# Will this change to a Trainium2 kernel pass its check?

The kernel runs 3 model parts in a row (internlm, longf, tinymoe) on the 8 cores of one Trainium2 chip. It is written with Tile and Bass and kept as a source tree under src/, which a build step joins into one file. The check builds it, runs it in the instruction-level simulator with the race detector on, and compares the outputs with a reference. The source before the change passes.

## The change

~~~diff
--- a/src/internlm/attend.py
+++ b/src/internlm/attend.py
@@ -37,7 +37,7 @@
     softmax.turned(k, u, where(k, u)[2], where(k, u)[4], k.nc.scalar)
 def mix_pe(k, u):
     i = ORDER[u // GROUP]
-    free = [(k.s.ve, i + 1), (k.s.me, u) if u else (k.s.gp, 3)]
+    free = [(k.s.ve, i + 1), *([(k.s.me, u)] if u else [])]
     softmax.mix_pe(k, u, k.bank[7][:, 0:128], [k.t.v[:, j] for j in range(i + 1)], free)
 def mixed_dve(k, u):
     i, g = ORDER[u // GROUP], u % GROUP
--- a/src/internlm/output.py
+++ b/src/internlm/output.py
@@ -2,20 +2,18 @@
 from src.internlm.config import BLOCKS, CHUNKS, FIRST, MIX0_IN, MIX_IN, OWN, UNITS, block
 def next_bank(k, b):
     return k.bank[5 + b][:, 0:128]
-def next_pe(k, j, free):
+def next_pe(k, j, b, free):
     pe, t, s = k.nc.tensor, k.t, k.s
-    k.stream.wait(pe, "xo", "wo_next", "wo_rest")
-    for b in range(2):
-        pe.wait_ge(*free[b])
-        pe.matmul(next_bank(k, b), block(t.xo[:, j], b), t.ident, start=True, stop=False, skip_group_check=True)
-    pe.wait_ge(getattr(s, f"x1t{j}"), MIX_IN)
-    for b in range(2):
-        accumulate(pe, next_bank(k, b), ((block(t.wo[:, c], b), t.mixT[:, j, c // 2, c % 2]) for c in range(CHUNKS)), new=False).then_inc(s.ob, 1)
-def next_dve(k, j, n):
-    dve, s = k.nc.vector, k.s
-    for b in range(2):
-        dve.wait_ge(s.ob, 2 * n + b + 1)
-        dve.tensor_copy(k.t.yT[:, j, b], next_bank(k, b)).then_inc(s.yb0, 1)
+    if j == b == 0:
+        k.stream.wait(pe, "xo", "wo_next", "wo_rest")
+    pe.wait_ge(*free)
+    pe.matmul(next_bank(k, b), block(t.xo[:, j], b), t.ident, start=True, stop=False, skip_group_check=True)
+    if b == 0:
+        pe.wait_ge(getattr(s, f"x1t{j}"), MIX_IN)
+    accumulate(pe, next_bank(k, b), ((block(t.wo[:, c], b), t.mixT[:, j, c // 2, c % 2]) for c in range(CHUNKS)), new=False).then_inc(s.ob, 1)
+def next_dve(k, j, b):
+    k.nc.vector.wait_ge(k.s.ob, 2 * j + b + 1)
+    k.nc.vector.tensor_copy(k.t.yT[:, j, b], next_bank(k, b)).then_inc(k.s.yb0, 1)
 def rest_block(k, b):
     return k.bank[1][:, 256 * (b - 2) : 256 * (b - 1)]
 def rest_begin_pe(k):
--- a/src/internlm/plan.py
+++ b/src/internlm/plan.py
@@ -32,10 +32,11 @@
         if h == 0:
             load("x1", rows_of_x(k, 1))
     load("wq", half(t.wq, "w_q", 0), half(t.wq, "w_q", 1))
+    load("x2", rows_of_x(k, 2))
+    by_tile = lambda n: ins["internlm_" + n].rearrange("(i p) e -> p i e", p=128)
+    load("turn", (t.cs[:, 0], by_tile("cos")), (t.cs[:, 1], by_tile("sin")))
 def load_more(k):
-    by_tile = lambda n: k.ins["internlm_" + n].rearrange("(i p) e -> p i e", p=128)
-    k.stream.load("turn", (k.t.cs[:, 0], by_tile("cos")), (k.t.cs[:, 1], by_tile("sin")))
-    for i in range(2, TILES):
+    for i in range(3, TILES):
         k.stream.load(f"x{i}", rows_of_x(k, i))
 def load_output(k):
     t, x, w = k.t, k.ins["internlm_x"], k.ins["internlm_w_o"].rearrange("(c p) n -> p c n", p=128)
--- a/src/longf/attend.py
+++ b/src/longf/attend.py
@@ -31,7 +31,7 @@
     return k.bank[7 - 4 * (u % 2)][0:64, 0:128]
 def mix_pe(k, u):
     t, h, n = where(u)
-    free = [(k.s.me, max(u - 1, FIRST_UNIT))]
+    free = [(k.s.gp, 3)] if u == FIRST_UNIT else [(k.s.me, max(u - 1, FIRST_UNIT))]
     softmax.mix_pe(k, u, mix_bank(k, u), [k.t.vv[:, j, 64 * h : 64 * h + 64] for j in range(n // 128)], free)
 def mixed_dve(k, u):
     t, h, n = where(u)
--- a/src/longf/handover.py
+++ b/src/longf/handover.py
@@ -2,16 +2,16 @@
 from src.common.routes import IDS, order, rank
 from src.internlm.config import tile_of
 from src.longf.config import HALO, LOCAL_TILE, LOCAL_TOKEN, MATES, PARTS, X_IN, X_OUT
-def block(k, arm, j, b, n):
+def block(k, arm, j, b):
     g, t, s, me = k.nc.gpsimd, k.t, k.s, rank(arm)
-    g.wait_ge(s.yb0, n + 1)
+    g.wait_ge(s.yb0, 2 * j + b + 1)
     l, m, lo = LOCAL_TILE[me // MATES][tile_of(me // MATES, j)], me % MATES, 64 * (me % 2)
     part = (t.lx[lo : lo + 64, l, 4 + m // 2], t.yT[0:64, j, b], lo) if b else (t.lx[:, l, m], t.yT[:, j, b], 0)
     send_all(g, arm, {peer: [part] for peer in order(me)[::2]}, getattr(s, f"x2r{l}{b}"), s.x2s)
-def halo(k, arm):
+def halo(k, arm, n):
     g, t, s, me = k.nc.gpsimd, k.t, k.s, rank(arm)
-    g.wait_ge(s.ld, 1)
-    g.wait_ge(s.la, 1)
+    g.wait_ge(s.ld, n)
+    g.wait_ge(s.la, n)
     inner = [(t.kk[:, 0, 256:384], t.kk[:, 0, 128:256], 0), (t.kk[0:64, 1, 256:384], t.kk[0:64, 1, 128:256], 0), (t.vv[:, 2], t.vv[:, 1], 0)]
     send_all(g, arm, {me ^ 4: inner}, s.x2h, s.x2hs)
 def own(k, arm):
--- a/src/longf/plan.py
+++ b/src/longf/plan.py
@@ -17,21 +17,21 @@
 LOCAL = "lk lq ld la xl wj lo st pr rs ct xb xf xt xv up ge dn dc dd zz yb".split()
 REMOTE = [*(f"x2r{l}{b}" for l in range(2) for b in range(2)), "x2h", *(f"x{n}{r}" for n in ("3r", "4b") for r in range(4)), "x4r", "y1r"]
 SENT = ["x2s", "x2hs", "x3s", "x4s", "x4bs", "y1s"]
-def load_heads(k):
+def heads(k):
+    loads = []
     for dst, n in ((k.t.wk2, "w_k"), (k.t.wq2, "w_q"), (k.t.wv2, "w_v")):
         rows = k.ins["longf_" + n].rearrange("(m r) n -> r m n", r=QUARTER)
-        ends = [(dst[64 * a : 64 * a + 64, 4:6], rows[128:QUARTER, a::2]) for a in range(2)]
-        k.stream.load("heads_" + n, (dst[:, 0:4], rows[0:128]), *ends)
+        parts = [(dst[:, 0:4], rows[0:128]), *((dst[64 * a : 64 * a + 64, 4:6], rows[128:QUARTER, a::2]) for a in range(2))]
+        loads += [(j, *part) for j, part in zip(k.stream.book("heads_" + n, len(parts)), parts)]
+    return loads
+def load_small(k):
+    row = lambda n, lo, hi: k.ins["longf_" + n][lo:hi].unsqueeze(0)
     parts = ((B_V, "b_v", 0, 192), (B_Q, "b_q", 0, 192), (B_K, "b_k", 0, 128), (B_3 + 64, "b_k", 128, 192))
-    k.stream.load("biases", *((k.t.rows[64:65, at : at + hi - lo], k.ins["longf_" + n][lo:hi].unsqueeze(0)) for at, n, lo, hi in parts))
-def load_small(k):
-    t, ins = k.t, k.ins
-    row = lambda n, lo, hi: ins["longf_" + n][lo:hi].unsqueeze(0)
-    half = lambda n, h: row(n, HALF * h, HALF * h + HALF).to_broadcast([64, HALF])
-    k.stream.load("bo", (t.rows[0:1, 768:1536], row("b_o", 0, 768)))
-    k.stream.load("vec", *((t.vec[64 * h : 64 * h + 64, j], half(n, h)) for j, n in enumerate(("g_a", "b_a", "g_m", "b_m")) for h in range(2)))
-    k.stream.load("bup", (t.rows[0:1, 0:768], row("b_up", 0, 768)))
-    k.stream.load("bdown", (t.rows[32:33, 0:768], row("b_down", 0, 768)))
+    k.stream.load("biases", *((k.t.rows[64:65, at : at + hi - lo], row(n, lo, hi)) for at, n, lo, hi in parts))
+    for name, n, part, at in (("bo", "b_o", 0, 768), ("bup", "b_up", 0, 0), ("bdown", "b_down", 32, 0)):
+        k.stream.load(name, (k.t.rows[part : part + 1, at : at + 768], row(n, 0, 768)))
+    both = lambda n: k.ins["longf_" + n].rearrange("(h n) -> h n", h=2).unsqueeze(1).to_broadcast([2, 64, HALF])
+    k.stream.load("vec", *((k.t.vec[:, j], both(n)) for j, n in enumerate(("g_a", "b_a", "g_m", "b_m"))))
 def load_rows(k, name, dst, source):
     src = k.ins["longf_" + source].rearrange("(c p) n -> p c n", p=128)
     k.stream.load(name, *((dst[:, c], src[:, c]) for c in range(6)), cut=SHORT)
--- a/src/longf/project.py
+++ b/src/longf/project.py
@@ -1,15 +1,14 @@
 from src.common.matmul import accumulate
 from src.common.types import ACT, ALU
 from src.longf.config import B_3, B_K, B_Q, B_V, CHUNKS, PARTS, SCALE, X_IN
-ORDER = (1, 0)
 KBANK, QBANK = (5, 2), (6, 3)
 def join_pool(k):
     g, t = k.nc.gpsimd, k.t
     k.stream.wait(g, "heads_w_q", "heads_w_k")
     for n, w in enumerate((t.wq2, t.wk2)):
         g.tensor_copy(t.w3[:, :, 64 * n : 64 * n + 64], w[:, :, 128:192]).then_inc(k.s.wj, 1)
-def pe(k, n, free):
-    pe, t, s, l = k.nc.tensor, k.t, k.s, ORDER[n]
+def pe(k, n, l, free):
+    pe, t, s = k.nc.tensor, k.t, k.s
     if n == 0:
         k.stream.wait(pe, "heads_w_k", "heads_w_q", "heads_w_v", "biases")
         pe.wait_ge(s.wj, 2)
@@ -29,15 +28,15 @@
     last.then_inc(s.lk, 1)
     accumulate(pe, qacc[:, 0:128], ((t.wq2[:, c, 0:128], x[c]) for c in range(CHUNKS)), new=False)
     accumulate(pe, qacc[:, 128:320], ((x[c], t.wv2[:, c]) for c in range(CHUNKS)), new=False).then_inc(s.lq, 1)
-def dve(k, n):
-    dve, t, l, acc = k.nc.vector, k.t, ORDER[n], k.bank[KBANK[n]]
+def dve(k, n, l):
+    dve, t, acc = k.nc.vector, k.t, k.bank[KBANK[n]]
     here = slice(128 * l, 128 * l + 128)
     dve.wait_ge(k.s.lk, n + 1)
     dve.tensor_copy(t.kk[:, 0, here], acc[:, 0:128])
     dve.tensor_copy(t.kk[0:64, 1, here], acc[64:128, 128:256])
     dve.tensor_scalar(t.q[0:64, 1, here], acc[0:64, 128:256], SCALE, None, ALU.mult).then_inc(k.s.ld, 1)
-def act(k, n):
-    a, t, l, acc = k.nc.scalar, k.t, ORDER[n], k.bank[QBANK[n]]
+def act(k, n, l):
+    a, t, acc = k.nc.scalar, k.t, k.bank[QBANK[n]]
     a.wait_ge(k.s.lq, n + 1)
     a.activation(t.q[:, 0, 128 * l : 128 * l + 128], acc[:, 0:128], ACT.Copy, scale=SCALE)
     a.copy(t.vv[:, l], acc[:, 128:320]).then_inc(k.s.la, 1)
--- a/src/order/attention.py
+++ b/src/order/attention.py
@@ -12,13 +12,16 @@
         (first if rank(arm) < MATES else second)(k)
 def sp(k):
     plan.load(k)
-    mplan.load_small(k)
+    k.here = k.nc.sync.partition_id() == 0
     plan.load_more(k)
     plan.load_output(k)
-    k.here = k.nc.sync.partition_id() == 0
-    lplan.load_heads(k)
     plan.load_rest(k)
-    mplan.load_pieces(k, 0, 2)
+    heads_left = lplan.heads(k)
+    for n in range(6):
+        mplan.load_parts(k, 0, n, n + 1)
+        for part in heads_left[3 * n // 2 : 3 * (n + 1) // 2]:
+            k.stream.start(*part)
+    mplan.load_small(k)
     lplan.load_small(k)
 def pe(k):
     warm.ones_pe(k, 8, 6)
@@ -31,12 +34,10 @@
     project.pe(k, 0, 8, 16, ("wk", "wv"))
     project.pe(k, 1, 0, 16, ("wk", "wv"))
     project.pe(k, 0, 0, 16, ("wq",))
-    gates.pe(k)
     turn.pe(k, 2)
     project.pe(k, 1, 0, 16, ("wq",))
-    project.pe(k, 2, 0, 3)
+    project.pe(k, 2, 0, 8)
     heads.pe(k, 0)
-    project.pe(k, 2, 3, 8)
     turn.pe(k, 3)
     project.pe(k, 2, 8, 9)
     heads.pe(k, 1)
@@ -55,64 +56,67 @@
     project.pe(k, 3, 9, 12)
     attend.scores_pe(k, 2)
     attend.scores_pe(k, 3)
+    project.pe(k, 3, 12, 16)
     turn.pe(k, 4)
-    project.pe(k, 3, 12, 16)
-    project.pe(k, 4, 0, 4)
     attend.turn_pe(k, 2)
-    project.pe(k, 4, 4, 6)
+    project.pe(k, 4, 0, 2)
     attend.turn_pe(k, 3)
     attend.mix_pe(k, 2)
     heads.pe(k, 3)
+    project.pe(k, 4, 2, 6)
     attend.mix_pe(k, 3)
-    project.pe(k, 4, 6, 8)
     attend.scores_pe(k, 4)
     attend.scores_pe(k, 5)
-    project.pe(k, 4, 8, 10)
+    project.pe(k, 4, 6, 11)
     attend.scores_pe(k, 6)
     attend.scores_pe(k, 7)
-    project.pe(k, 4, 10, 12)
     attend.turn_pe(k, 4)
-    project.pe(k, 4, 12, 14)
+    project.pe(k, 4, 11, 14)
     attend.turn_pe(k, 5)
     attend.mix_pe(k, 4)
     project.pe(k, 4, 14, 16)
     attend.mix_pe(k, 5)
-    attend.turn_pe(k, 6)
-    attend.turn_pe(k, 7)
-    attend.mix_pe(k, 6)
-    attend.mix_pe(k, 7)
     by_half(k, k.nc.tensor, first_pe, second_pe)
 def first_pe(k):
     s = k.s
-    output.next_pe(k, 1, [(s.ex, 6), (s.ex, 6)])
-    heads.pe(k, 4)
-    output.next_pe(k, 0, [(s.yb0, 1), (s.yb0, 2)])
-    attend.scores_pe(k, 8)
-    attend.scores_pe(k, 9)
-    attend.turn_pe(k, 8)
-    lproject.pe(k, 0, (s.yb0, 4))
-    attend.mix_pe(k, 8)
-    attend.turn_pe(k, 9)
-    attend.mix_pe(k, 9)
-    lproject.pe(k, 1, (s.ex, 10))
-def second_pe(k):
-    s = k.s
+    for b in range(2):
+        output.next_pe(k, 0, b, (s.ex, 6))
+    for u in (6, 7):
+        attend.turn_pe(k, u)
+        attend.mix_pe(k, u)
     heads.pe(k, 4)
     attend.scores_pe(k, 8)
     attend.scores_pe(k, 9)
-    output.next_pe(k, 0, [(s.ex, 6), (s.ex, 6)])
+    for b in range(2):
+        output.next_pe(k, 1, b, (s.yb0, b + 1))
     attend.turn_pe(k, 8)
+    attend.mix_pe(k, 8)
     attend.turn_pe(k, 9)
+    lproject.pe(k, 0, 0, (s.yb0, 4))
+    attend.mix_pe(k, 9)
+    lproject.pe(k, 1, 1, (s.ex, 10))
+def second_pe(k):
+    s = k.s
+    for u in (6, 7):
+        attend.turn_pe(k, u)
+        attend.mix_pe(k, u)
+    heads.pe(k, 4)
+    attend.scores_pe(k, 8)
+    attend.scores_pe(k, 9)
+    output.next_pe(k, 0, 0, (s.ex, 6))
+    attend.turn_pe(k, 8)
     attend.mix_pe(k, 8)
+    output.next_pe(k, 0, 1, (s.ex, 6))
+    attend.turn_pe(k, 9)
     attend.mix_pe(k, 9)
-    lproject.pe(k, 0, (s.yb0, 2))
-    output.next_pe(k, 1, [(s.ld, 1), (s.la, 1)])
-    lproject.pe(k, 1, (s.ex, 10))
+    lproject.pe(k, 0, 1, (s.yb0, 2))
+    output.next_pe(k, 1, 0, (s.ld, 1))
+    output.next_pe(k, 1, 1, (s.la, 1))
+    lproject.pe(k, 1, 0, (s.ex, 10))
 def act(k):
     k.nc.scalar.preload_act_table_set("natural_log_exp_and_others")
     for i in range(3):
         norm.act(k, i)
-    gates.act(k)
     project.value_act(k, 0)
     norm.act(k, 3)
     heads.act(k, 0)
@@ -147,13 +151,17 @@
     attend.exp_act(k, 9)
     attend.turned_act(k, 8)
     attend.turned_act(k, 9)
-    for n in range(2):
-        lproject.act(k, n)
+    by_half(k, k.nc.scalar, first_act, second_act)
+def first_act(k):
+    lproject.act(k, 0, 0)
+    lproject.act(k, 1, 1)
+def second_act(k):
+    lproject.act(k, 0, 1)
+    lproject.act(k, 1, 0)
 def dve(k):
     for i in range(2):
         for b in range(2):
             turn.dve(k, i, b)
-    gates.diagonal_dve(k)
     project.products_dve(k, 0)
     turn.dve(k, 2, 0)
     turn.dve(k, 2, 1)
@@ -169,10 +177,10 @@
     attend.mixed_dve(k, 1)
     attend.max_dve(k, 2)
     attend.max_dve(k, 3)
-    turn.dve(k, 4, 0)
     project.products_dve(k, 3)
     project.sums(k, 3, 1, k.nc.vector)
     attend.weigh_dve(k, 2)
+    turn.dve(k, 4, 0)
     attend.weigh_dve(k, 3)
     turn.dve(k, 4, 1)
     attend.mixed_dve(k, 2)
@@ -193,53 +201,66 @@
     attend.mixed_dve(k, 7)
     by_half(k, k.nc.vector, first_dve, second_dve)
 def first_dve(k):
+    output.next_dve(k, 0, 0)
+    output.next_dve(k, 0, 1)
+    attend.mixed_dve(k, 6)
+    attend.mixed_dve(k, 7)
+    attend.max_dve(k, 8)
+    attend.max_dve(k, 9)
     output.next_dve(k, 1, 0)
-    output.next_dve(k, 0, 1)
+    attend.weigh_dve(k, 8)
+    output.next_dve(k, 1, 1)
+    attend.weigh_dve(k, 9)
+    attend.mixed_dve(k, 8)
+    lproject.dve(k, 0, 0)
+    attend.mixed_dve(k, 9)
+    gates.diagonal_dve(k)
+    lproject.dve(k, 1, 1)
+def second_dve(k):
+    attend.mixed_dve(k, 6)
+    attend.mixed_dve(k, 7)
     attend.max_dve(k, 8)
     attend.max_dve(k, 9)
     attend.weigh_dve(k, 8)
-    attend.weigh_dve(k, 9)
-    lproject.dve(k, 0)
-    attend.mixed_dve(k, 8)
-    attend.mixed_dve(k, 9)
-    lproject.dve(k, 1)
-def second_dve(k):
-    attend.max_dve(k, 8)
-    attend.max_dve(k, 9)
     output.next_dve(k, 0, 0)
-    attend.weigh_dve(k, 8)
     attend.weigh_dve(k, 9)
     attend.mixed_dve(k, 8)
+    output.next_dve(k, 0, 1)
     attend.mixed_dve(k, 9)
-    lproject.dve(k, 0)
+    lproject.dve(k, 0, 1)
+    gates.diagonal_dve(k)
+    output.next_dve(k, 1, 0)
     output.next_dve(k, 1, 1)
-    lproject.dve(k, 1)
+    lproject.dve(k, 1, 0)
 def pool(k):
     consts.pool(k)
     for i in range(3):
         for half in range(2):
             project.sums(k, i, half, k.nc.gpsimd)
-    project.sums(k, 3, 0, k.nc.gpsimd)
-    lproject.join_pool(k)
     for arm in k.nc.gpsimd.switch_core_id(n=IDS):
-        for i in (1, 2, 3):
-            gather.tile(k, arm, i)
+        gather.tile(k, arm, 1)
+        project.sums(k, 3, 0, k.nc.gpsimd)
+        gather.tile(k, arm, 2)
+        gather.tile(k, arm, 3)
         project.sums(k, 4, 0, k.nc.gpsimd)
+        lproject.join_pool(k)
         (first_pool if rank(arm) < MATES else second_pool)(k, arm)
         handover.own(k, arm)
 def first_pool(k, arm):
-    for n, (j, b) in enumerate(((1, 0), (1, 1), (0, 0), (0, 1))):
-        handover.block(k, arm, j, b, n)
+    handover.block(k, arm, 0, 0)
+    handover.block(k, arm, 0, 1)
     gather.first(k, arm)
-    handover.halo(k, arm)
+    handover.block(k, arm, 1, 0)
+    handover.block(k, arm, 1, 1)
     gather.tile(k, arm, 4)
+    handover.halo(k, arm, 2)
 def second_pool(k, arm):
     gather.first(k, arm)
-    handover.block(k, arm, 0, 0, 0)
-    handover.block(k, arm, 0, 1, 1)
+    handover.block(k, arm, 0, 0)
+    handover.block(k, arm, 0, 1)
     gather.tile(k, arm, 4)
-    handover.halo(k, arm)
-    handover.block(k, arm, 1, 0, 2)
-    handover.block(k, arm, 1, 1, 3)
+    handover.halo(k, arm, 1)
+    handover.block(k, arm, 1, 0)
+    handover.block(k, arm, 1, 1)
 PROGRAMS = (consts.act, sp, pool, pe, act, dve)
 
--- a/src/order/longf.py
+++ b/src/order/longf.py
@@ -1,12 +1,14 @@
 from src.internlm import output as first
 from src.longf import attend, handover, plan, scatter
+from src.tinymoe import gates
 from src.tinymoe import plan as mplan
 def sp(k):
     handover.out_sp(k)
     plan.load_output(k)
     plan.load_up(k)
-    mplan.load_pieces(k, 2, 4)
+    mplan.load_pieces(k, 1, 4)
 def pe(k):
+    gates.pe(k)
     first.rest_begin_pe(k)
     for u in (10, 11, 12):
         attend.scores_pe(k, u)
@@ -34,6 +36,7 @@
     for step, u in zip("xxtxttxxtxtt", (10, 11, 10, 12, 11, 12, 13, 14, 13, 15, 14, 15)):
         (attend.exp_act if step == "x" else attend.turned_act)(k, u)
 def dve(k):
+    gates.dve(k)
     steps = {"m": attend.max_dve, "w": attend.weigh_dve, "o": attend.mixed_dve}
     for step, u in zip("mmwmwowoommwmwowoo", (10, 11, 10, 12, 11, 10, 12, 11, 12, 13, 14, 13, 15, 14, 13, 15, 14, 15)):
         steps[step](k, u)
--- a/src/tinymoe/gates.py
+++ b/src/tinymoe/gates.py
@@ -1,4 +1,5 @@
 from src.common.types import ALU
+from src.internlm.config import UNITS
 from src.tinymoe.config import EXPERTS, TOKENS
 def diagonal_dve(k):
     dve, t, gp = k.nc.vector, k.t, k.s.gp
@@ -12,9 +13,10 @@
 def pe(k):
     pe, t, s = k.nc.tensor, k.t, k.s
     pe.wait_ge(s.gp, 2)
+    pe.wait_ge(s.me, UNITS)
     pe.matmul(k.bank[7][:, 0 : EXPERTS * TOKENS], t.ones[0:TOKENS, :], t.diag.rearrange("t e u -> t (e u)"), start=True, stop=True).then_inc(s.gq, 1)
-def act(k):
-    a, t, s = k.nc.scalar, k.t, k.s
-    a.wait_ge(s.gq, 1)
-    a.copy(t.gb.rearrange("p e t -> p (e t)"), k.bank[7][:, 0 : EXPERTS * TOKENS]).then_inc(s.gp, 1)
+def dve(k):
+    dve, t, s = k.nc.vector, k.t, k.s
+    dve.wait_ge(s.gq, 1)
+    dve.tensor_copy(t.gb.rearrange("p e t -> p (e t)"), k.bank[7][:, 0 : EXPERTS * TOKENS]).then_inc(s.gp, 1)
 
~~~

## Review

The change moves gate broadcasting after attention, splits output steps by block, and reorders loads; src/order/attention.py and src/order/longf.py hold the engine orders that it rewrites. Which steps stand in the last part of the vector engine and on the pool engine before the change?

~~~text
$ cat -n src/order/attention.py | sed -n '161,240p'
161	    turn.dve(k, 3, 0)
162	    turn.dve(k, 3, 1)
163	    attend.max_dve(k, 0)
164	    attend.max_dve(k, 1)
165	    project.products_dve(k, 2)
166	    attend.weigh_dve(k, 0)
167	    attend.weigh_dve(k, 1)
168	    attend.mixed_dve(k, 0)
169	    attend.mixed_dve(k, 1)
170	    attend.max_dve(k, 2)
171	    attend.max_dve(k, 3)
172	    turn.dve(k, 4, 0)
173	    project.products_dve(k, 3)
174	    project.sums(k, 3, 1, k.nc.vector)
175	    attend.weigh_dve(k, 2)
176	    attend.weigh_dve(k, 3)
177	    turn.dve(k, 4, 1)
178	    attend.mixed_dve(k, 2)
179	    attend.mixed_dve(k, 3)
180	    attend.max_dve(k, 4)
181	    attend.max_dve(k, 5)
182	    attend.weigh_dve(k, 4)
183	    attend.max_dve(k, 6)
184	    attend.max_dve(k, 7)
185	    attend.weigh_dve(k, 5)
186	    attend.mixed_dve(k, 4)
187	    attend.weigh_dve(k, 6)
188	    attend.weigh_dve(k, 7)
189	    attend.mixed_dve(k, 5)
190	    project.products_dve(k, 4)
191	    project.sums(k, 4, 1, k.nc.vector)
192	    attend.mixed_dve(k, 6)
193	    attend.mixed_dve(k, 7)
194	    by_half(k, k.nc.vector, first_dve, second_dve)
195	def first_dve(k):
196	    output.next_dve(k, 1, 0)
197	    output.next_dve(k, 0, 1)
198	    attend.max_dve(k, 8)
199	    attend.max_dve(k, 9)
200	    attend.weigh_dve(k, 8)
201	    attend.weigh_dve(k, 9)
202	    lproject.dve(k, 0)
203	    attend.mixed_dve(k, 8)
204	    attend.mixed_dve(k, 9)
205	    lproject.dve(k, 1)
206	def second_dve(k):
207	    attend.max_dve(k, 8)
208	    attend.max_dve(k, 9)
209	    output.next_dve(k, 0, 0)
210	    attend.weigh_dve(k, 8)
211	    attend.weigh_dve(k, 9)
212	    attend.mixed_dve(k, 8)
213	    attend.mixed_dve(k, 9)
214	    lproject.dve(k, 0)
215	    output.next_dve(k, 1, 1)
216	    lproject.dve(k, 1)
217	def pool(k):
218	    consts.pool(k)
219	    for i in range(3):
220	        for half in range(2):
221	            project.sums(k, i, half, k.nc.gpsimd)
222	    project.sums(k, 3, 0, k.nc.gpsimd)
223	    lproject.join_pool(k)
224	    for arm in k.nc.gpsimd.switch_core_id(n=IDS):
225	        for i in (1, 2, 3):
226	            gather.tile(k, arm, i)
227	        project.sums(k, 4, 0, k.nc.gpsimd)
228	        (first_pool if rank(arm) < MATES else second_pool)(k, arm)
229	        handover.own(k, arm)
230	def first_pool(k, arm):
231	    for n, (j, b) in enumerate(((1, 0), (1, 1), (0, 0), (0, 1))):
232	        handover.block(k, arm, j, b, n)
233	    gather.first(k, arm)
234	    handover.halo(k, arm)
235	    gather.tile(k, arm, 4)
236	def second_pool(k, arm):
237	    gather.first(k, arm)
238	    handover.block(k, arm, 0, 0, 0)
239	    handover.block(k, arm, 0, 1, 1)
240	    gather.tile(k, arm, 4)
~~~

In the unchanged vector order lines 192 and 193 hold mixed_dve 6 and 7; the change leaves both in place and adds the same steps to first_dve and second_dve. What does mixed_dve write?

~~~text
$ cat -n src/internlm/attend.py | sed -n '1,48p'
1	from src.common import softmax
2	from src.internlm.config import FIRST, GROUP, ORDER, TILES
3	def where(k, u):
4	    i, g = ORDER[u // GROUP], u % GROUP
5	    if i == 0:
6	        return i, g, 128, k.bank[0][:, 128 * g : 128 * g + 128], k.bank16[4]
7	    if i < TILES - 1:
8	        return i, g, 128 * (i + 1), k.bank[5 + g], k.bank16[4]
9	    two = k.every[:, 0:2] if g == 0 else k.every[:, 2:4]
10	    return i, g, 640, two.rearrange("p b n -> p (b n)"), k.bank16[1 if g else 4]
11	def both(engine, u, sem):
12	    if ORDER[u // GROUP] == 0:
13	        engine.wait_ge(sem, (u | 1) + 1)
14	def scores_pe(k, u):
15	    i, g, n, s, _ = where(k, u)
16	    free = [] if g else [(k.s.ke, i + 1)]
17	    if i == 0:
18	        free += [(k.s.xe, 2 * TILES)]
19	    elif i < TILES - 1:
20	        free += [(k.s.ex, u - 1)] if u >= GROUP else []
21	    else:
22	        free += [(k.s.ve, TILES)] if g else [(k.s.ex, u)]
23	    q, keys = k.t.qkT[:, g, 128 * i : 128 * i + 128], k.t.qkT[:, 2]
24	    softmax.scores_pe(k, u, s, [(q, keys[:, lo : min(lo + 512, n)], lo) for lo in range(0, n, 512)], [(k.t.causal, n - 128)], free)
25	def max_dve(k, u):
26	    both(k.nc.vector, u, k.s.sc)
27	    softmax.max_dve(k, u, where(k, u)[3], where(k, u)[2])
28	def exp_act(k, u):
29	    both(k.nc.scalar, u, k.s.mx)
30	    softmax.exp_act(k, u, where(k, u)[3], where(k, u)[2])
31	def weigh_dve(k, u):
32	    softmax.weigh_dve(k, u, where(k, u)[2])
33	def turn_pe(k, u):
34	    free = [(k.s.ex, 9)] if u == 9 else [(k.s.te, u), (k.s.ke, 2 if u < GROUP else 3)]
35	    softmax.turn_pe(k, u, where(k, u)[2], where(k, u)[4], free)
36	def turned_act(k, u):
37	    softmax.turned(k, u, where(k, u)[2], where(k, u)[4], k.nc.scalar)
38	def mix_pe(k, u):
39	    i = ORDER[u // GROUP]
40	    free = [(k.s.ve, i + 1), (k.s.me, u) if u else (k.s.gp, 3)]
41	    softmax.mix_pe(k, u, k.bank[7][:, 0:128], [k.t.v[:, j] for j in range(i + 1)], free)
42	def mixed_dve(k, u):
43	    i, g = ORDER[u // GROUP], u % GROUP
44	    mix, mine = k.bank[7][:, 0:128], k.t.mine[:, i]
45	    if i == 0:
46	        softmax.mixed(k, u, mix.rearrange("e (d t) -> e d t", t=FIRST), mine.rearrange("e (d h t) -> e h d t", h=GROUP, t=FIRST)[:, g], k.nc.vector)
47	    else:
48	        softmax.mixed(k, u, mix, mine[:, 128 * g : 128 * g + 128], k.nc.vector)
~~~

Which waits and increments do the shared softmax steps carry?

~~~text
$ cat -n src/common/softmax.py | sed -n '1,55p'
1	from src.common.matmul import accumulate
2	from src.common.types import ACT, ALU, X
3	SECOND = 10
4	def ring(k, name, u, n):
5	    return getattr(k.t, name if u < SECOND else name + "2")[:, u % 2, 0:n]
6	def scores_pe(k, u, s, parts, masks, free):
7	    pe = k.nc.tensor
8	    for sem, value in free:
9	        pe.wait_ge(sem, value)
10	    todo = [(a, b, lo, True) for a, b, lo in parts] + [(k.t.ident, m, lo, False) for m, lo in masks]
11	    for n, (a, b, lo, new) in enumerate(todo):
12	        last = pe.matmul(s[:, lo : lo + b.shape[-1]], a, b, start=new, stop=n == len(todo) - 1, skip_group_check=True)
13	    last.then_inc(k.s.sc, 1)
14	def max_dve(k, u, s, n):
15	    k.nc.vector.wait_ge(k.s.sc, u + 1)
16	    k.nc.vector.tensor_reduce(k.t.stat[:, u, 0:1], s[:, 0:n], X, ALU.max, negate=True).then_inc(k.s.mx, 1)
17	def exp_act(k, u, s, n):
18	    act = k.nc.scalar
19	    if u >= 2:
20	        act.wait_ge(k.s.nm, u - 1)
21	    act.wait_ge(k.s.mx, u + 1)
22	    act.activation(ring(k, "p", u, n), s[:, 0:n], ACT.Exp, bias=k.t.stat[:, u, 0:1], accum_out=k.t.stat[:, u, 1:2]).then_inc(k.s.ex, 1)
23	def weigh_dve(k, u, n):
24	    dve = k.nc.vector
25	    dve.wait_ge(k.s.ex, u + 1)
26	    dve.reciprocal(k.t.stat[:, u, 2:3], k.t.stat[:, u, 1:2]).then_inc(k.s.rc, 1)
27	    if u >= 2:
28	        dve.wait_ge(k.s.pt, u - 1)
29	    dve.wait_ge(k.s.rc, u + 1)
30	    dve.tensor_scalar(ring(k, "pn", u, n), ring(k, "p", u, n), k.t.stat[:, u, 2:3], None, ALU.mult).then_inc(k.s.nm, 1)
31	def turn_pe(k, u, n, bank, free):
32	    pe = k.nc.tensor
33	    for sem, value in free:
34	        pe.wait_ge(sem, value)
35	    pe.wait_ge(k.s.nm, u + 1)
36	    for lo in range(0, n, 128):
37	        last = pe.transpose(bank[:, lo : lo + 128], ring(k, "pn", u, n)[:, lo : lo + 128], k.t.ident)
38	    last.then_inc(k.s.pt, 1)
39	def turned(k, u, n, bank, engine):
40	    if u >= 2:
41	        engine.wait_ge(k.s.pv, u - 1)
42	    engine.wait_ge(k.s.pt, u + 1)
43	    copy = engine.tensor_copy if engine is k.nc.vector else engine.copy
44	    copy(ring(k, "pT", u, n), bank[:, 0:n]).then_inc(k.s.te, 1)
45	def mix_pe(k, u, mix, values, free):
46	    pe = k.nc.tensor
47	    for sem, value in free:
48	        pe.wait_ge(sem, value)
49	    pe.wait_ge(k.s.te, u + 1)
50	    weights = ring(k, "pT", u, 128 * len(values))
51	    accumulate(pe, mix, ((v, weights[:, 128 * j : 128 * j + 128]) for j, v in enumerate(values))).then_inc(k.s.pv, 1)
52	def mixed(k, u, mix, dst, engine):
53	    engine.wait_ge(k.s.pv, u + 1)
54	    copy = engine.tensor_copy if engine is k.nc.vector else engine.copy
55	    copy(dst, mix).then_inc(k.s.me, 1)
~~~

The change leans on the counts me, gp, yb0 and ex for bank reuse, on ob for finished output blocks and on x1t for arrived mixes. Where does the whole of src wait on or raise me, gp and gq, so that doubled steps can be counted?

~~~text
$ grep -rnE 's\.(me|gp|gq|ve|ex)\b|"(me|gp|gq)"|\b(me|gp)\b.*split' src
src/tinymoe/gates.py:4:    dve, t, gp = k.nc.vector, k.t, k.s.gp
src/tinymoe/gates.py:14:    pe.wait_ge(s.gp, 2)
src/tinymoe/gates.py:15:    pe.matmul(k.bank[7][:, 0 : EXPERTS * TOKENS], t.ones[0:TOKENS, :], t.diag.rearrange("t e u -> t (e u)"), start=True, stop=True).then_inc(s.gq, 1)
src/tinymoe/gates.py:18:    a.wait_ge(s.gq, 1)
src/tinymoe/gates.py:19:    a.copy(t.gb.rearrange("p e t -> p (e t)"), k.bank[7][:, 0 : EXPERTS * TOKENS]).then_inc(s.gp, 1)
src/tinymoe/plan.py:16:LOCAL = "gp gq rq xs hp hw hr hs mg mu sl sb hd dw yy pd pa sm su".split()
src/internlm/project.py:10:        pe.wait_ge(k.s.ve, i - 1)
src/internlm/project.py:45:    a.activation(t.v[:, i], k.bank[2 + i % 2][:, 384:512], ACT.Copy, scale=t.rms[:, i : i + 1]).then_inc(k.s.ve, 1)
src/internlm/plan.py:17:LOCAL = "idl con sq tx xe acc rp ra ve kt ke sc mx ex rc nm pt te pv me ob yb0 oo ys nt nv".split()
src/internlm/attend.py:20:        free += [(k.s.ex, u - 1)] if u >= GROUP else []
src/internlm/attend.py:22:        free += [(k.s.ve, TILES)] if g else [(k.s.ex, u)]
src/internlm/attend.py:34:    free = [(k.s.ex, 9)] if u == 9 else [(k.s.te, u), (k.s.ke, 2 if u < GROUP else 3)]
src/internlm/attend.py:40:    free = [(k.s.ve, i + 1), (k.s.me, u) if u else (k.s.gp, 3)]
src/internlm/gather.py:5:    k.nc.gpsimd.wait_ge(k.s.me, GROUP * (ORDER.index(i) + 1))
src/common/softmax.py:22:    act.activation(ring(k, "p", u, n), s[:, 0:n], ACT.Exp, bias=k.t.stat[:, u, 0:1], accum_out=k.t.stat[:, u, 1:2]).then_inc(k.s.ex, 1)
src/common/softmax.py:25:    dve.wait_ge(k.s.ex, u + 1)
src/common/softmax.py:55:    copy(dst, mix).then_inc(k.s.me, 1)
src/order/attention.py:87:    output.next_pe(k, 1, [(s.ex, 6), (s.ex, 6)])
src/order/attention.py:97:    lproject.pe(k, 1, (s.ex, 10))
src/order/attention.py:103:    output.next_pe(k, 0, [(s.ex, 6), (s.ex, 6)])
src/order/attention.py:110:    lproject.pe(k, 1, (s.ex, 10))
src/longf/output.py:10:    pe.wait_ge(s.ex, FIRST_UNIT + UNITS)
src/longf/mlp.py:30:        pe.wait_ge(s.me, FIRST_UNIT + UNITS)
src/longf/attend.py:14:        free = {1: [], 2: [(k.s.ex, FIRST_UNIT)]}.get(u - FIRST_UNIT, [(k.s.ex, u - 2)])
src/longf/attend.py:34:    free = [(k.s.me, max(u - 1, FIRST_UNIT))]
src/longf/scatter.py:7:        g.wait_ge(s.me, FIRST_UNIT + UNITS)
src/longf/scatter.py:14:    k.nc.sync.wait_ge(k.s.me, FIRST_UNIT + UNITS)
~~~

Softmax line 55 shows each mixed step raising me by one, lines 53 to 55 waiting on pv, and attend.py line 40 letting the next mix overwrite bank 7 at me of u. Which constants and helper functions does src/internlm/config.py define?

~~~text
$ grep -rnE . src/internlm/config.py
1:TOKENS, WIDTH, HEAD = 640, 2048, 128
2:TILES = 5
3:CHUNKS = 16
4:GROUP = 2
5:SCALE = 0.088388348
6:UNITS = TILES * GROUP
7:ORDER = (1, 2, 3, 0, 4)
8:MATES, OWN = 4, 2
9:FIRST = 64
10:RANGES = ((0, 192), (768, 320))
11:BLOCKS = 4
12:MIX0_IN, MIX_IN = 8 * 2, 4 * 4 + 4 * 2
13:MIX0_OUT, MIX_OUT = 8 * 2, OWN * 4 * 4 + OWN * 4 * 2
14:def block(ap, b):
15:    return ap[:, 128 * b : 128 * b + 128]
16:def tile_of(die, j):
17:    return 1 + OWN * die + j
18:def columns_of(rank):
19:    (a, n), (b, m) = RANGES
20:    return [(a + n * (rank % MATES), 0, n), (b + m * (rank % MATES), n, m)]
~~~

Pool's gather of tiles waits on me, seen in gather.py line 5. Which rows of mine does gather.py read, and towards which counts does it send them?

~~~text
$ grep -rnE . src/internlm/gather.py
1:from src.common.exchange import send_all
2:from src.common.routes import NEAR, order, rank
3:from src.internlm.config import FIRST, GROUP, MATES, MIX0_OUT, ORDER, OWN
4:def done(k, i):
5:    k.nc.gpsimd.wait_ge(k.s.me, GROUP * (ORDER.index(i) + 1))
6:def tile(k, arm, i):
7:    g, t, s, me = k.nc.gpsimd, k.t, k.s, rank(arm)
8:    done(k, i)
9:    die, j = divmod(i - 1, OWN)
10:    to = t.mixT[:, j, me].rearrange("e h t -> e (h t)")
11:    send_all(g, arm, {peer: [(to, t.mine[:, i], 0)] for peer in order(me) if peer // MATES == die}, getattr(s, f"x1t{j}"), s.x1s)
12:def first(k, arm):
13:    g, t, s, me = k.nc.gpsimd, k.t, k.s, rank(arm)
14:    done(k, 0)
15:    to, mine = t.mixT0[:, me].rearrange("e h t -> e (h t)"), t.mine[:, 0].rearrange("e (d n) -> e d n", n=GROUP * FIRST)
16:    send_all(g, arm, {peer: [(to, mine[:, peer // MATES], 0)] for peer in order(me)}, s.x1r0, s.x1s0, NEAR, 8)
17:def sent_first(k, engine):
18:    engine.wait_ge(k.s.x1s0, MIX0_OUT)
~~~

gather.py line 5 and config line 7 put tile 0 on units 6 and 7 and tile 4 on units 8 and 9, waiting for me of 8 and 10; a doubled mixed 6 and 7 would rewrite mine[:, 0] after me of 8. What does gates.py wait on?

~~~text
$ cat -n src/tinymoe/gates.py | sed -n '1,19p'
1	from src.common.types import ALU
2	from src.tinymoe.config import EXPERTS, TOKENS
3	def diagonal_dve(k):
4	    dve, t, gp = k.nc.vector, k.t, k.s.gp
5	    k.stream.wait(dve, "gates")
6	    dve.wait_ge(k.s.idl, 16)
7	    dve.tensor_copy(t.gtf, t.gt).then_inc(gp, 1)
8	    dve.wait_ge(gp, 1)
9	    for e in range(EXPERTS):
10	        last = dve.tensor_scalar(t.diag[:, e], t.ident[0:TOKENS, 0:TOKENS], t.gtf[:, e : e + 1], None, ALU.mult)
11	    last.then_inc(gp, 1)
12	def pe(k):
13	    pe, t, s = k.nc.tensor, k.t, k.s
14	    pe.wait_ge(s.gp, 2)
15	    pe.matmul(k.bank[7][:, 0 : EXPERTS * TOKENS], t.ones[0:TOKENS, :], t.diag.rearrange("t e u -> t (e u)"), start=True, stop=True).then_inc(s.gq, 1)
16	def act(k):
17	    a, t, s = k.nc.scalar, k.t, k.s
18	    a.wait_ge(s.gq, 1)
19	    a.copy(t.gb.rearrange("p e t -> p (e t)"), k.bank[7][:, 0 : EXPERTS * TOKENS]).then_inc(s.gp, 1)
~~~

The order of the local tiles moves into arguments of lproject.pe, dve and act. Which arrivals and banks does src/longf/project.py wait for, so that a stall or a wrong half can be judged?

~~~text
$ cat -n src/longf/project.py | sed -n '1,43p'
1	from src.common.matmul import accumulate
2	from src.common.types import ACT, ALU
3	from src.longf.config import B_3, B_K, B_Q, B_V, CHUNKS, PARTS, SCALE, X_IN
4	ORDER = (1, 0)
5	KBANK, QBANK = (5, 2), (6, 3)
6	def join_pool(k):
7	    g, t = k.nc.gpsimd, k.t
8	    k.stream.wait(g, "heads_w_q", "heads_w_k")
9	    for n, w in enumerate((t.wq2, t.wk2)):
10	        g.tensor_copy(t.w3[:, :, 64 * n : 64 * n + 64], w[:, :, 128:192]).then_inc(k.s.wj, 1)
11	def pe(k, n, free):
12	    pe, t, s, l = k.nc.tensor, k.t, k.s, ORDER[n]
13	    if n == 0:
14	        k.stream.wait(pe, "heads_w_k", "heads_w_q", "heads_w_v", "biases")
15	        pe.wait_ge(s.wj, 2)
16	    pe.wait_ge(*free)
17	    ones, row = t.ones[64:65, :], lambda at, lo, hi: t.rows[64:65, at + lo : at + hi]
18	    kacc, qacc = k.bank[KBANK[n]], k.bank[QBANK[n]]
19	    biases = [(kacc[:, 0:128], row(B_K, 0, 128), ones), (kacc[:, 128:256], row(B_3, 0, 128), ones), (qacc[:, 0:128], row(B_Q, 0, 128), ones), (qacc[:, 128:320], ones, row(B_V, 0, 192))]
20	    for j, (out, left, right) in enumerate(biases):
21	        pe.matmul(out, left, right, start=j % 2 == 0, stop=False, skip_group_check=True)
22	    x = [t.lx[:, l, c] for c in range(CHUNKS)]
23	    for b, chunks in enumerate(PARTS):
24	        pe.wait_ge(getattr(s, f"x2r{l}{b}"), X_IN)
25	        for c in chunks:
26	            ends = c == CHUNKS - 1
27	            pe.matmul(kacc[:, 0:128], t.wk2[:, c, 0:128], x[c], start=False, stop=ends, skip_group_check=True)
28	            last = pe.matmul(kacc[:, 128:256], t.w3[:, c], x[c], start=False, stop=ends, skip_group_check=True)
29	    last.then_inc(s.lk, 1)
30	    accumulate(pe, qacc[:, 0:128], ((t.wq2[:, c, 0:128], x[c]) for c in range(CHUNKS)), new=False)
31	    accumulate(pe, qacc[:, 128:320], ((x[c], t.wv2[:, c]) for c in range(CHUNKS)), new=False).then_inc(s.lq, 1)
32	def dve(k, n):
33	    dve, t, l, acc = k.nc.vector, k.t, ORDER[n], k.bank[KBANK[n]]
34	    here = slice(128 * l, 128 * l + 128)
35	    dve.wait_ge(k.s.lk, n + 1)
36	    dve.tensor_copy(t.kk[:, 0, here], acc[:, 0:128])
37	    dve.tensor_copy(t.kk[0:64, 1, here], acc[64:128, 128:256])
38	    dve.tensor_scalar(t.q[0:64, 1, here], acc[0:64, 128:256], SCALE, None, ALU.mult).then_inc(k.s.ld, 1)
39	def act(k, n):
40	    a, t, l, acc = k.nc.scalar, k.t, ORDER[n], k.bank[QBANK[n]]
41	    a.wait_ge(k.s.lq, n + 1)
42	    a.activation(t.q[:, 0, 128 * l : 128 * l + 128], acc[:, 0:128], ACT.Copy, scale=SCALE)
43	    a.copy(t.vv[:, l], acc[:, 128:320]).then_inc(k.s.la, 1)
~~~

LOCAL_TILE picks the local tile that handover.block sends to, and X_IN is the count that lproject.pe waits for. What does src/longf/config.py set?

~~~text
$ grep -rnE . src/longf/config.py
1:WIDTH, HEADS, HEAD = 768, 3, 64
2:CHUNKS = 6
3:HIDDEN = 6
4:MATES = 4
5:HALF = 384
6:OWN = 64
7:QUARTER = 192
8:PARTS = (range(4), (4, 5))
9:FIRST_UNIT = 10
10:UNITS = 6
11:SCALE = 0.125
12:LOCAL_TILE = ({1: 0, 2: 1}, {4: 0, 3: 1})
13:LOCAL_TOKEN = (0, 64, 128, 192, 128, 192, 0, 64)
14:B_V, B_Q, B_3, B_K = 0, 192, 320, 448
15:X_IN, X_OUT, HALO = 4 * 4, 4 * 16, 8
16:MIX_IN, MIX_OUT = 4, 4 * 4
17:X1_IN, X1_OUT = 4 * 4, 4 * 4
18:PART_IN, PART_OUT = 8, 2 * 2 * 8
~~~

Gather sends mine by send_all. Which engine starts the transfer in src/common/exchange.py?

~~~text
$ grep -rnE . src/common/exchange.py
1:from concourse.bass import Dst, RemoteDMATransfer
2:from src.common.routes import ALL, near, rank, route, shares
3:def send(g, to, out, in_, recv, sent):
4:    pid, rid, mask = to
5:    g.remote_dma(out, in_, recv, sent, pid, rid, mask)
6:def port(partition):
7:    return partition % 32 // 4 * 2 + partition // 64
8:def dealt(moves, engines, turn, rows):
9:    visits = {}
10:    for out, in_, base in moves:
11:        for lo in range(0, out.shape[0], rows):
12:            visits.setdefault(port(base + lo), []).append((out[lo : lo + rows], in_[lo : lo + rows]))
13:    pieces = [(p, visits[p][n]) for n in range(max(map(len, visits.values()))) for p in sorted(visits) if n < len(visits[p])]
14:    for e in range(engines):
15:        mine = pieces[e::engines]
16:        first = turn * max(1, len({p for p, _ in mine}) // 4) % len(mine)
17:        yield [piece for _, piece in mine[first:] + mine[:first]]
18:def send_all(g, arm, moves, recv, sent, own=ALL, rows=4):
19:    transfers = []
20:    for close in (True, False):
21:        peers = [p for p in moves if near(arm, p) == close]
22:        for peer, engines in zip(peers, shares(own if close else route(arm, peers[0])[2], len(peers)) if peers else ()):
23:            pid, rid, _ = route(arm, peer)
24:            for engine, pieces in zip(engines, dealt(moves[peer], len(engines), rank(arm), rows)):
25:                pieces = [([in_], [Dst(out, rid=rid, pnc=pid, write_sem=recv)]) for out, in_ in pieces]
26:                transfers.append(RemoteDMATransfer(dma_engine_mask=1 << engine, pieces=pieces))
27:    g.remote_dma_fused(transfers, local_sem=sent)
~~~

exchange.py line 27 starts the send on the given engine, gpsimd in gather.py. Doubled mixed_dve 6 and 7 weigh most. Does the check of the changed kernel report the race on mine[:, 0]?

## Verdict

1. The change adds mixed_dve 6 and 7 to first_dve and second_dve, but leaves src/order/attention.py lines 192 and 193, so the vector engine runs both units twice. softmax.py line 55 raises me each time.
2. Before, me of 8 meant that mine[:, 0] was final: config.py line 7 puts tile 0 on units 6 and 7. gather.py lines 14 to 16 wait for me of 8, then send mine[:, 0] from gpsimd.
3. Now line 193 already gives 8. The second copies rewrite mine[:, 0] with nothing ordering them against that send. This is a data race; head 0 also receives unit 7's mix from bank 7.
4. The surplus of two gives me of 10 before mixed_dve 8 and 9. gather.tile 4 may send mine[:, 4] early, and mix_pe 9, waiting for me of 9, may overwrite bank 7 while mixed_dve 8 reads it.
5. Gates on bank 7: diagonal_dve follows mixed_dve 9 on the vector engine and gates.pe waits for gp of 2, so this stays ordered.
6. Stalls: die 0 waits for tile 1 in x1t0, sent at me of 2; both lproject orders follow LOCAL_TILE.
7. Open: the vec load's shapes. The race decides.

Forecast: data race.

## The check

~~~text
tile_stack_internlm_longf_tinymoe.py: 44 modules, 1789 lines
E   concourse.bass_interp.WorkerRaceCondition: Worker process crashed during simulation: 5 (exit code 1), 6 (exit code 1), 7 (exit code 1), 8 (exit code 1)
E   Worker 5 raised bass_rust.RaceCondition: Single-core race (core 4)
E   WRITE(timed_kernel/mine_121) without proper synchronization with prior op READ(timed_kernel/mine_121) that updates x1s0 to 16, but this WRITE only waited on x1s0 >= 0. The prior op reads the source of core 4's remote-DMA group 3 and is complete once directions 0 to 48 of the group's 128 have arrived (directions are numbered from 0, transfer by transfer: first the read_sems of a transfer's sources on other cores, then the write_sems of its destinations; a group in which some transfer has neither has one more direction, which never arrives): 16 of them arrived; core 4 semaphore 117: arrival value 1, this WRITE is ordered after 0; core 4 semaphore 117: arrival value 1, this WRITE is ordered after 0; core 4 semaphore 117: arrival value 1, this WRITE is ordered after 0; core 4 semaphore 117: arrival value 1, this WRITE is ordered after 0; core 4 semaphore 117: arrival value 1, this WRITE is ordered after 0; core 4 semaphore 117: arrival value 1, this WRITE is ordered after 0; core 4 semaphore 117: arrival value 1, this WRITE is ordered after 0; core 4 semaphore 117: arrival value 1, t
E   Prior Instruction I-4658 :  PL RemoteDMAHostgenTriggerAnt wait:S[me]>=8 out=[dt.bfloat16@timed_kernel/mixT0_135_set+33280:[[1024, 8], [1, 128]], dt.bfloat16@timed_kernel/mixT0_135_set+41472:[[1024, 8], [1, 128]], dt.bfloat16@timed_kernel/mixT0_135_set+49664:[[1024, 8], [1, 128]], dt.bfloat16@timed_kernel/mixT0_135_set+57856:[[1024, 8], [1, 128]], dt.bfloat16@timed_kernel/mixT0_135_set+512:[[1024, 8], [1, 128]], dt.bfloat16@timed_kernel/mixT0_135_set+8704:[[1024, 8], [1, 128]], dt.bfloat16@timed_kernel/mixT0_135_set+16896:[[1024, 8], [1, 128]], dt.bfloat16@timed_kernel/mixT0_135_set+25088:[[1024, 8], [1, 128]], dt.bfloat16@timed_kernel/mixT0_135_set+98816:[[1024, 8], [1, 128]], dt.bfloat16@timed_kernel/mixT0_135_set+107008:[[1024, 8], [1, 128]], dt.bfloat16@timed_kernel/mixT0_135_set+115200:[[1024, 8], [1, 128]], dt.bfloat16@timed_kernel/mixT0_135_set+123392:[[1024, 8], [1, 128]], dt.bfloat16@timed_kernel/mixT0_135_set+66048:[[1024, 8], [1, 128]], dt.bfloat16@timed_kernel/mixT0_135_set+74240:[[1024, 8], [1, 128]], dt.bfloat16@timed_kernel/mixT0_135_set+82432:[[1024, 8], [1, 128]],
E   (The other workers' errors are in this exception's `raised`, and on stderr.)
1 failed
~~~

## Finding the cause

The check reports a race: core 4 writes mine while the gpsimd send that waited for me of 8 still reads it, as the verdict expected. Which lines of the changed src/order/attention.py call mixed_dve, sums on the vector engine and by_half?

~~~text
$ grep -rnE 'mixed_dve|sums\(k, 4, 1|by_half|def (first|second)_dve|next_dve' src/order/attention.py
10:def by_half(k, engine, first, second):
79:    by_half(k, k.nc.tensor, first_pe, second_pe)
154:    by_half(k, k.nc.scalar, first_act, second_act)
176:    attend.mixed_dve(k, 0)
177:    attend.mixed_dve(k, 1)
186:    attend.mixed_dve(k, 2)
187:    attend.mixed_dve(k, 3)
194:    attend.mixed_dve(k, 4)
197:    attend.mixed_dve(k, 5)
199:    project.sums(k, 4, 1, k.nc.vector)
200:    attend.mixed_dve(k, 6)
201:    attend.mixed_dve(k, 7)
202:    by_half(k, k.nc.vector, first_dve, second_dve)
203:def first_dve(k):
204:    output.next_dve(k, 0, 0)
205:    output.next_dve(k, 0, 1)
206:    attend.mixed_dve(k, 6)
207:    attend.mixed_dve(k, 7)
210:    output.next_dve(k, 1, 0)
212:    output.next_dve(k, 1, 1)
214:    attend.mixed_dve(k, 8)
216:    attend.mixed_dve(k, 9)
219:def second_dve(k):
220:    attend.mixed_dve(k, 6)
221:    attend.mixed_dve(k, 7)
225:    output.next_dve(k, 0, 0)
227:    attend.mixed_dve(k, 8)
228:    output.next_dve(k, 0, 1)
229:    attend.mixed_dve(k, 9)
232:    output.next_dve(k, 1, 0)
233:    output.next_dve(k, 1, 1)
~~~

The printed message names worker 5, core 4, and its tail on the later write was cut. Which instruction does check.log name as the current one?

~~~text
$ grep -rnE 'Current Instruction|raised bass_rust|WRITE\(timed|READ\(timed' check.log
319:E   Worker 5 raised bass_rust.RaceCondition: Single-core race (core 4)
320:E   WRITE(timed_kernel/mine_121) without proper synchronization with prior op READ(timed_kernel/mine_121) that updates x1s0 to 16, but this WRITE only waited on x1s0 >= 0. The prior op reads the source of core 4's remote-DMA group 3 and is complete once directions 0 to 48 of the group's 128 have arrived (directions
~~~

The changed file shows mixed_dve 6 and 7 at lines 200 and 201 and again at 206, 207, 220 and 221; the lines found in check.log name a write of mine on core 4 and no current instruction. Does removing the shared pair cure the race while the per-half order stays?

The printed message sets a write of mine on core 4 against the read by the gpsimd remote send that waited for me of 8. The write is likely the second mixed_dve 6, which waits for pv of 7 and copies bank 7 into mine for tile 0. Changed src/order/attention.py runs it at line 200 and mixed_dve 7 at line 201, then both again at lines 220 and 221 in second_dve (206 and 207 in first_dve). The first pair lifts me to 8, so gather.first, through done in src/internlm/gather.py line 5, starts sending mine[:, 0]. The second mixed_dve 6 finds pv already past 7 and rewrites mine[:, 0] during the send. The change set this off by adding the per-half copies and leaving the shared pair ahead of by_half.

~~~diff
--- a/src/order/attention.py
+++ b/src/order/attention.py
@@ -197,8 +197,6 @@
     attend.mixed_dve(k, 5)
     project.products_dve(k, 4)
     project.sums(k, 4, 1, k.nc.vector)
-    attend.mixed_dve(k, 6)
-    attend.mixed_dve(k, 7)
     by_half(k, k.nc.vector, first_dve, second_dve)
 def first_dve(k):
     output.next_dve(k, 0, 0)
~~~

The check likely passes: each half then runs mixed_dve 6 and 7 once, me reaches 8 only when mine[:, 0] is final and 10 only after units 8 and 9. The first half keeps its first two output blocks ahead of the mixes of units 6 and 7, as the tensor order does.

~~~text
tile_stack_internlm_longf_tinymoe.py: 44 modules, 1787 lines
Relative error of output 0 in the simulator: 3.439e-03
Relative error of output 1 in the simulator: 5.690e-03
Relative error of output 2 in the simulator: 6.905e-03
1 passed
~~~

## Why

The changed src/order/attention.py ran mixed_dve 6 and 7 on the vector engine once ahead of by_half and again in first_dve and second_dve. Each copy raises me by one, so the first pair brought me to 8, the count at which gather.first in src/internlm/gather.py sends mine[:, 0]. The second pair then rewrote mine[:, 0] with no wait for that send. The check raised RaceCondition on a write of mine on core 4 against the send's read; the printed part does not name the writing instruction. With only the shared pair removed, the check passed. The runs do not isolate the early me counts for units 8 and 9. In these sources, the wait for me of 8 protected mine[:, 0] where units 6 and 7 were each copied once, and failed where they were copied twice.

Read before the verdict: src/order/attention.py:161-240, src/internlm/attend.py:1-48, src/common/softmax.py:1-55, src/tinymoe/gates.py:1-19, src/longf/project.py:1-43.
